# Will this change to a Trainium2 kernel pass its check?

The kernel runs 3 model parts in a row (falcon3, mt5d, qwen306) on the 8 cores of one Trainium2 chip. It is written with Tile and Bass and kept as a source tree under src/, which a build step joins into one file. The check builds it, runs it in the instruction-level simulator with the race detector on, and compares the outputs with a reference. The source before the change passes.

## The change

~~~diff
--- a/src/common/norms.py
+++ b/src/common/norms.py
@@ -16,29 +16,43 @@
     def __init__(self, k, tiles, tokens, dim, sq, gained, factor):
         self.k, self.tiles, self.tokens, self.dim = k, tiles, tokens, dim
         self.sq, self.gained, self.factor, self.read = sq, gained, factor, None
-    def begin(self, x, gain, after):
+    def begin(self, x, gain, after, out=None):
         k = self.k
+        r = self.tiles // 2
+        out = self.gained if out is None else out
+        k.V.wait(after)
+        wide = k.c.col(gain).unsqueeze(3).to_broadcast([128, r, 2, self.tokens])
+        split = "p (r m) n -> p r m n"
+        self.ready = k.V.up(k.dve.tensor_tensor(out[:].rearrange(split, m=2), x.rearrange(split, m=2), wide, ALU.mult))
         k.A.wait(after, self.read)
         self.squares = k.A.up(k.act.activation(self.sq[:], x, ACT.Square))
-        k.V.wait(after)
-        r = self.tiles // 2
-        wide = k.c.col(gain).unsqueeze(3).to_broadcast([128, r, 2, self.tokens])
-        split = "p (r m) n -> p r m n"
-        self.ready = k.V.up(k.dve.tensor_tensor(self.gained[:].rearrange(split, m=2), x.rearrange(split, m=2), wide, ALU.mult))
-    def end(self, bank, out, warming=None):
+        k.section.uses("V", out, k.c.cols)
+    def sums(self, bank, column=None):
         k, n = self.k, self.tokens
-        if warming:
-            warm(k, *warming)
         k.P.wait(self.squares)
         for i in range(self.tiles):
             mm = k.pe.matmul(bank[:, 0:n], k.c.ones[:], self.sq[:, i, :], start=i == 0, stop=i == self.tiles - 1)
+        if column is not None:
+            for i in range(self.tiles):
+                mm = k.pe.matmul(bank[0:n, 64:65], self.sq[:, i, :], k.c.ones[:, 0:1], start=False, stop=i == self.tiles - 1, skip_group_check=True)
         self.read = k.P.up(mm)
-        factor = rsqrt(k, self.factor[:], bank[:, 0:n], self.dim, self.read)
+        k.section.uses("P", self.sq, k.c.ones)
+        k.section.uses("A", bank, k.c.eps)
+        return self.read
+    def factors(self, bank, column=None):
+        k, n = self.k, self.tokens
+        mark = self.sums(bank, column)
+        done = rsqrt(k, self.factor[:], bank[:, 0:n], self.dim, mark)
+        if column is not None:
+            done = rsqrt(k, column, bank[0:n, 64:65], self.dim, mark)
+        k.section.uses("V", self.factor)
+        return done
+    def scaled(self, bank, out, warming):
+        k = self.k
+        warm(k, *warming)
+        factor = self.factors(bank)
         m = out.shape[2]
         k.V.wait(factor, self.ready)
-        k.section.uses("P", self.sq, k.c.ones)
-        k.section.uses("V", self.gained, self.factor, k.c.cols)
-        k.section.uses("A", bank, k.c.eps)
         wide = self.factor[:, 0:m].unsqueeze(1).to_broadcast([128, self.tiles, m])
         return k.V.up(k.dve.tensor_tensor(out, self.gained[:, :, 0:m], wide, ALU.mult))
 
--- a/src/mt5d/qkv.py
+++ b/src/mt5d/qkv.py
@@ -1,9 +1,9 @@
-from src.common.kernel import ALU
+from src.common.kernel import ACT, ALU
 from src.common.products import columns, plain
 def begin(k, y0):
     p = k.m
     src = k.f.y0T[:, 0:6, :]
-    p.norm.begin(src, "mt5d_g_a", y0)
+    p.norm.begin(src, "mt5d_g_a", y0, p.h)
     k.G.wait(y0)
     p.x_in = k.G.up(k.pool.tensor_copy(p.x[:], src))
     k.section.uses("AVG", k.f.y0T, p.x)
@@ -11,34 +11,43 @@
     c = k.c
     k.dve.tensor_scalar(k.m.mask[:], c.key_at[:], c.core[:, 0:1], -1.0e30, ALU.is_gt, ALU.mult)
     k.section.uses("V", k.m.mask, c.key_at, c.core)
-def keys_values(k, h):
+def factored(k, out, bank, full, factor):
+    n = out.shape[2]
+    k.V.wait(full, factor)
+    b = k.bank[bank][:, 0:192].rearrange("p (i n) -> p i n", i=6)[:, :, 0:n]
+    return k.V.up(k.dve.tensor_tensor(out, b, k.m.r[:, 0:n].unsqueeze(1).to_broadcast([128, 6, n]), ALU.mult))
+def keys_values(k, factor):
     p = k.m
-    k.P.wait(h, *p.w_in["wk"])
-    full = columns(k, k.bank[6], p.wk, p.h, 6, 6, 32, plain)
-    k.A.wait(full)
-    free = [k.A.up(k.act.copy(p.k[:], k.bank[6][:, 0:192].rearrange("p (i n) -> p i n", i=6)[:, :, 0:24]))]
-    for bank, lo, hi, line, copy in ((7, 0, 512, k.V, k.dve.tensor_copy), (5, 512, 768, k.A, k.act.copy)):
+    k.P.wait(p.norm.ready, *p.w_in["wk"])
+    keys = factored(k, p.k[:], 6, columns(k, k.bank[6], p.wk, p.h, 6, 6, 32, plain), factor)
+    col = p.small[0:32, 15:16]
+    for bank, lo, hi in ((7, 0, 512), (5, 512, 768)):
         b = k.bank[bank]
         k.P.wait(*p.w_in["wv"])
         for j in range(6):
             mm = k.pe.matmul(b[0:32, 0:hi - lo], p.h[:, j, :], p.wv[:, j, lo:hi], start=j == 0, stop=j == 5)
-        line.wait(k.P.up(mm))
-        free.append(line.up(copy(p.v[:, lo:hi], b[0:32, 0:hi - lo])))
+        full = k.P.up(mm)
+        if bank == 7:
+            k.V.wait(full, factor)
+            k.V.up(k.dve.tensor_scalar(p.v[:, lo:hi], b[0:32, 0:hi - lo], col, None, ALU.mult))
+        else:
+            k.A.wait(full, factor)
+            k.A.up(k.act.activation(p.v[:, lo:hi], b[0:32, 0:hi - lo], ACT.Copy, scale=col))
     k.section.uses("P", p.h, p.wk, p.wv)
-    k.section.finish(free[0], p.k)
-    k.section.uses("VA", p.v, k.bank[5], k.bank[6], k.bank[7])
-    return free
+    k.section.finish(keys, p.k)
+    k.section.uses("VA", p.v, p.small, p.r, k.bank[5], k.bank[6], k.bank[7])
 def send(k):
     p = k.m
     k.x.gather(p.k_all[:], p.k[:].rearrange("p i n -> p (i n)"), "R p f -> S p R f")
     for u in range(2):
         k.x.gather(p.v_all[u][:], p.v[12 * u:12 * u + 12, :], "R p f -> S (R p) f", block=u == 1)
-def query(k, name, h, bank):
+def query(k, name, bank, factor=None, sums=None):
     p = k.m
     w = getattr(p, name)
-    k.P.wait(h, *p.w_in[name])
-    k.A.wait(columns(k, k.bank[bank], w, p.h, 6, 6, 32, plain))
-    p.q_in = k.A.up(k.act.copy(p.q[:], k.bank[bank][:, 0:192].rearrange("p (i n) -> p i n", i=6)))
+    if sums is not None:
+        factor = p.norm.factors(k.bank[sums])
+    k.P.wait(p.norm.ready, *p.w_in[name])
+    p.q_in = factored(k, p.q[:], bank, columns(k, k.bank[bank], w, p.h, 6, 6, 32, plain), factor)
     k.section.uses("P", w, p.h)
-    k.section.uses("A", p.q, k.bank[bank])
+    k.section.uses("V", p.q, p.r, k.bank[bank])
 
--- a/src/qwen306/ffn.py
+++ b/src/qwen306/ffn.py
@@ -16,17 +16,21 @@
     k.section.uses("P", parts_in, k.c.ident)
     k.section.uses("VPA", p.x, out, b)
     return k.V.up(k.dve.tensor_tensor(out[:], b[:, 0:128].rearrange("p (i n) -> p i n", i=8), p.x[:], ALU.add))
-def hidden(k, h, banks):
+def hidden(k, sums, bank):
     p = k.q
-    b = [k.bank[i] for i in banks]
-    k.P.wait(h, *p.w_in["gate"], *p.w_in["up"])
-    k.A.wait(columns(k, b[0], p.gate, p.h, 3, 8, 16, plain))
-    act = k.A.up(k.act.activation(p.g[:], b[0][:, 0:48], ACT.Silu))
-    k.V.wait(columns(k, b[1], p.up, p.h, 3, 8, 16, plain), act)
+    b = k.bank[bank]
+    factor = p.norm.factors(k.bank[sums])
+    k.P.wait(p.norm.ready, *p.w_in["gate"], *p.w_in["up"])
+    columns(k, b, p.gate, p.h, 3, 8, 16, plain)
+    k.V.wait(columns(k, b, p.up, p.h, 3, 8, 16, plain, at=48), factor)
+    wide = p.r[:].unsqueeze(1).to_broadcast([128, 6, 16])
+    scaled = k.V.up(k.dve.tensor_tensor(p.g[:].rearrange("p i (m n) -> p (i m) n", n=16), b[:, 0:96].rearrange("p (m n) -> p m n", n=16), wide, ALU.mult))
+    k.A.wait(scaled)
+    act = k.A.up(k.act.activation(p.act[:], p.g[:, 0, :], ACT.Silu))
+    k.V.wait(act)
     k.section.uses("P", p.gate, p.up, p.h, p.hid)
-    k.section.uses("V", p.g, b[1])
-    k.section.uses("A", b[0])
-    return k.V.up(k.dve.tensor_tensor(p.hid[:].rearrange("p m n -> p (m n)"), p.g[:], b[1][:, 0:48], ALU.mult))
+    k.section.uses("V", p.g, p.act, p.r, b)
+    return k.V.up(k.dve.tensor_tensor(p.hid[:].rearrange("p m n -> p (m n)"), p.act[:], p.g[:, 1, :], ALU.mult))
 def rows(k, total_in, banks):
     p, c = k.q, k.c
     k.P.wait(total_in)
--- a/src/qwen306/plan.py
+++ b/src/qwen306/plan.py
@@ -29,6 +29,7 @@
         self.hg = E.take("q_hg", [128, 8, 16], F32, live)
         self.sq = E.take("q_sq", [128, 8, 16], BF16, live)
         self.r = E.take("q_r", [128, 16], F32, live)
+        self.col = E.take("q_col", [16, 1], F32, live)
         self.u, self.usq, self.ur, self.t = (E.take("q_" + n, [128, 48], F32, live) for n in ("u", "usq", "ur", "t"))
         self.q = E.take("q_q", [128, 16, 2], BF16, live)
         self.k = E.take("q_k", [128, 16], BF16, live)
@@ -39,7 +40,8 @@
         self.pT = E.take("q_pT", [128, 5, 32], BF16, live)
         self.mix = E.take("q_mix", [128, 2, 16], BF16, live)
         self.part = [E.take(f"q_part{i}", [128, 128], BF16, live) for i in range(2)]
-        self.g = E.take("q_g", [128, 48], F32, live)
+        self.g = E.take("q_g", [128, 2, 48], F32, live)
+        self.act = E.take("q_act", [128, 48], F32, live)
         self.hid = E.take("q_hid", [128, 3, 16], BF16, live)
         S = a.region("S", 8, 5)
         self.y2T = S.take("q_y2T", [128, 8, 16], F32, (Q_FFN, Q_OUT))
--- a/src/qwen306/qkv.py
+++ b/src/qwen306/qkv.py
@@ -1,7 +1,6 @@
-from src.common import norms
 from src.common.kernel import ACT, ALU
 from src.common.products import added, columns, plain
-from src.qwen306.config import HEAD
+from src.qwen306.config import DIM, EPS, HEAD
 def take_x(k, bank):
     p = k.q
     b = k.bank[bank]
@@ -9,16 +8,23 @@
     first = k.V.up(k.dve.tensor_copy(p.x0[:, 0:6, :], b[:, 0:96].rearrange("p (i n) -> p i n", i=6)))
     k.V.wait(first)
     all_ = k.V.up(k.dve.tensor_copy(p.x0[:, 6:8, :], p.x0[:, 0:2, :]))
-    p.norm.begin(p.x0[:], "qwen306_g_a", all_)
+    p.norm.begin(p.x0[:], "qwen306_g_a", all_, p.h)
     k.G.wait(all_)
     p.x_in = k.G.up(k.pool.tensor_copy(p.x[:], p.x0[:]))
     k.section.uses("P", k.m.next_in, k.c.ident)
     k.section.uses("VAG", p.x0, p.x)
     k.section.uses("V", b)
-def project(k, h):
-    p = k.q
+def project(k, sums):
+    p, c = k.q, k.c
     b, v = k.bank[2], k.bank[3]
-    k.P.wait(h, *p.w_in["wq"], *p.w_in["wk"], *p.w_in["wv"])
+    mark = p.norm.sums(k.bank[sums], column=True)
+    k.V.wait(mark)
+    scale = EPS * HEAD
+    p.s_in = k.V.up(k.dve.tensor_scalar(p.r[:], k.bank[sums][:, 0:16], scale / DIM, scale * EPS, ALU.mult, ALU.add))
+    k.A.wait(p.s_in)
+    k.A.wait(k.A.up(k.act.activation(p.col[:], k.bank[sums][0:16, 64:65], ACT.Ln, bias=c.eps[0:16, :], scale=1.0 / DIM)))
+    k.A.up(k.act.activation(p.col[:], p.col[:], ACT.Exp, scale=-0.5))
+    k.P.wait(p.norm.ready, *p.w_in["wq"], *p.w_in["wk"], *p.w_in["wv"])
     columns(k, b, p.wq, p.h, 2, 8, 16, plain)
     full = columns(k, b, p.wk, p.h, 1, 8, 16, plain, at=32)
     for j in range(8):
@@ -38,9 +44,15 @@
     total = k.P.up(k.pe.matmul(n[:, 0:48], c.ones_f[:], p.usq[:], start=True, stop=True))
     k.P.wait(u)
     half = k.P.up(k.pe.matmul(r[:, 0:48], c.turn[:], p.u[:], start=True, stop=True))
-    factor = norms.rsqrt(k, p.ur[:], n[:, 0:48], HEAD, total)
+    k.V.wait(total, p.s_in)
+    wide = p.r[:].unsqueeze(1).to_broadcast([128, 3, 16])
+    three = "p (h n) -> p h n"
+    sums = k.V.up(k.dve.tensor_tensor(p.ur[:].rearrange(three, h=3), n[:, 0:48].rearrange(three, h=3), wide, ALU.add))
+    k.A.wait(sums)
+    k.A.wait(k.A.up(k.act.activation(p.ur[:], p.ur[:], ACT.Ln, scale=1.0 / HEAD)))
+    factor = k.A.up(k.act.activation(p.ur[:], p.ur[:], ACT.Exp, scale=-0.5))
     k.A.wait(v_full)
-    k.A.up(k.act.copy(p.v[:], k.bank[3][0:16, 0:128]))
+    k.A.up(k.act.activation(p.v[:], k.bank[3][0:16, 0:128], ACT.Copy, scale=p.col[:]))
     k.V.wait(half)
     k.V.wait(k.V.up(k.dve.tensor_scalar(p.t[:], r[:, 0:48], c.head(1, 1), None, ALU.mult)))
     k.V.wait(k.V.up(k.dve.scalar_tensor_tensor(p.t[:], p.u[:], c.head(1, 0), p.t[:], ALU.mult, ALU.add)), factor)
@@ -54,5 +66,5 @@
         pad = k.dve.tensor_copy(p.qpad[:, i::4, 2 * i:2 * i + 2], p.q[:, i::4, :])
     p.pad_in = k.V.up(pad)
     k.section.uses("P", p.usq, p.v, p.qpad, p.qrow, c.turn, c.ones_f)
-    k.section.uses("VA", p.u, p.ur, p.t, p.q, p.k, c.cols, c.eps, k.bank[2], k.bank[3], n, r)
+    k.section.uses("VA", p.u, p.ur, p.t, p.q, p.k, p.r, p.col, c.cols, c.eps, k.bank[2], k.bank[3], n, r)
 
--- a/src/schedule.py
+++ b/src/schedule.py
@@ -50,7 +50,7 @@
     with Section(k):
         wo.squares(k)
         wo.residual(k)
-        k.w.hold(warm(k, 4, 18))
+        k.w.hold(warm(k, 4, 26))
         load.gate_up(k, 1)
     wo.send_squares(k)
     wo.send_residual(k)
@@ -79,25 +79,24 @@
         qkv.begin(k, reduce.add_up(k, 0, 6, 4, k.V))
         qkv.mask(k)
         down.product(k, (13,))
-        h = p.norm.end(k.bank[5], p.h[:])
+        factor = p.norm.factors(k.bank[5], p.small[0:32, 15:16])
         down.product(k, (14, 15))
-        k.section.uses("V", p.h)
+        k.section.uses("VA", p.small)
     with Section(k):
-        qkv.keys_values(k, h)
+        qkv.keys_values(k, factor)
     qkv.send(k)
     down.send(k, 6, 16)
     memory.tail(k)
     with Section(k):
-        qkv.query(k, "wq", h, 4)
+        qkv.query(k, "wq", 4, factor)
         warm(k, 7, 10)
     with Section(k):
         m_load.third(k)
         m_attention.run(k)
         out.add_to_x(k, "wo", 7)
-        p.norm.begin(p.x[:], "mt5d_g_c", p.x_in)
-        h = p.norm.end(k.bank[0], p.h[:], (2, 3))
-        warm(k, 2, 4)
-        qkv.query(k, "wcq", h, 1)
+        p.norm.begin(p.x[:], "mt5d_g_c", p.x_in, p.h)
+        warm(k, 2, 3)
+        qkv.query(k, "wcq", 1, sums=0)
     with Section(k):
         m_load.fourth(k)
         q_load.keys(k)
@@ -106,7 +105,7 @@
         cross.run(k)
         out.add_to_x(k, "wco", 1)
         p.norm.begin(p.x[:], "mt5d_g_m", p.x_in)
-        p.norm.end(k.bank[2], p.hn[:], (3, 3))
+        p.norm.scaled(k.bank[2], p.hn[:], (3, 3))
         k.section.uses("V", p.hn)
     k.x.gather(p.h_all[:], p.hn[:].rearrange("p i n -> p (i n)"), "R p f -> S p R f")
     with Section(k):
@@ -135,11 +134,9 @@
         q_load.values(k, 5, 8)
         q_load.rest(k)
         q_qkv.take_x(k, 4)
-        h = p.norm.end(k.bank[5], p.h[:], (7, 3))
-        warm(k, 7, 3)
-        q_qkv.turn(k, *q_qkv.project(k, h))
+        warm(k, 7, 4)
+        q_qkv.turn(k, *q_qkv.project(k, 5))
         warm(k, 7, 5)
-        k.section.uses("P", p.h)
         full, s2 = q_attention.scores(k)
         done = q_attention.rows(k, full, s2)
         warm(k, 5, 7)
@@ -154,13 +151,10 @@
     m_reduce.send(k)
     with Section(k):
         p.x_in = q_ffn.total(k, p.sum1, 5, p.x)
-        p.norm.begin(p.x[:], "qwen306_g_m", p.x_in)
-        h = p.norm.end(k.bank[6], p.h[:], (7, 2))
+        p.norm.begin(p.x[:], "qwen306_g_m", p.x_in, p.h)
         warm(k, 7, 3)
-        tables(k, SILU)
-        hid = q_ffn.hidden(k, h, (0, 1))
+        hid = q_ffn.hidden(k, 6, 0)
         q_ffn.parts(k, p.down, p.hid, 3, 2, p.part[1], hid, p.w_in["down"])
-        k.section.uses("P", p.h)
         warm(k, 7, 12)
     k.x.to_first(p.sum2[:], lambda r: p.sum2[:, r, :], p.part[1][:])
     with Section(k):
~~~

## Review

The change moves the normalization factor from before the projections to after them. How does src/common/norms.py order the squares, the factor and the gained product before the change?

~~~text
$ cat -n src/common/norms.py | sed -n '1,60p'
1	from src.common.kernel import ACT, ALU
2	from src.common.warm import warm
3	def rsqrt(k, out, total, dim, after):
4	    k.A.wait(after)
5	    k.A.wait(k.A.up(k.act.activation(out, total, ACT.Ln, bias=k.c.eps[0:out.shape[0], :], scale=1.0 / dim)))
6	    return k.A.up(k.act.activation(out, out, ACT.Exp, scale=-0.5))
7	def across(k, out, col, diag, bank, t, after):
8	    c = k.c
9	    k.V.wait(after)
10	    d = k.V.up(k.dve.tensor_scalar(diag[:, t, :], c.ident_f[:], col, None, ALU.mult))
11	    k.P.wait(d)
12	    mm = k.P.up(k.pe.matmul(bank[:, 0:128], c.ones_f[:], diag[:, t, :], start=True, stop=True))
13	    k.A.wait(mm)
14	    return k.A.up(k.act.copy(out, bank[:, 0:128]))
15	class Columns:
16	    def __init__(self, k, tiles, tokens, dim, sq, gained, factor):
17	        self.k, self.tiles, self.tokens, self.dim = k, tiles, tokens, dim
18	        self.sq, self.gained, self.factor, self.read = sq, gained, factor, None
19	    def begin(self, x, gain, after):
20	        k = self.k
21	        k.A.wait(after, self.read)
22	        self.squares = k.A.up(k.act.activation(self.sq[:], x, ACT.Square))
23	        k.V.wait(after)
24	        r = self.tiles // 2
25	        wide = k.c.col(gain).unsqueeze(3).to_broadcast([128, r, 2, self.tokens])
26	        split = "p (r m) n -> p r m n"
27	        self.ready = k.V.up(k.dve.tensor_tensor(self.gained[:].rearrange(split, m=2), x.rearrange(split, m=2), wide, ALU.mult))
28	    def end(self, bank, out, warming=None):
29	        k, n = self.k, self.tokens
30	        if warming:
31	            warm(k, *warming)
32	        k.P.wait(self.squares)
33	        for i in range(self.tiles):
34	            mm = k.pe.matmul(bank[:, 0:n], k.c.ones[:], self.sq[:, i, :], start=i == 0, stop=i == self.tiles - 1)
35	        self.read = k.P.up(mm)
36	        factor = rsqrt(k, self.factor[:], bank[:, 0:n], self.dim, self.read)
37	        m = out.shape[2]
38	        k.V.wait(factor, self.ready)
39	        k.section.uses("P", self.sq, k.c.ones)
40	        k.section.uses("V", self.gained, self.factor, k.c.cols)
41	        k.section.uses("A", bank, k.c.eps)
42	        wide = self.factor[:, 0:m].unsqueeze(1).to_broadcast([128, self.tiles, m])
43	        return k.V.up(k.dve.tensor_tensor(out, self.gained[:, :, 0:m], wide, ALU.mult))
~~~

Lines 19 to 43 of norms.py show that the old factor was ordered by squares and read, and the product by factor and ready at line 38. Where does src/schedule.py place the sections and banks around the changed norms?

~~~text
$ cat -n src/schedule.py | sed -n '1,80p'
1	from src.common.consts import Consts
2	from src.common.exchange import Exchange
3	from src.common.kernel import Kernel
4	from src.common.lines import Section
5	from src.common.norms import Columns
6	from src.common.warm import warm
7	from src.falcon3 import attention, down, ffn, front, load, plan, reduce, wo
8	from src.mt5d import attention as m_attention, cross, ffn as m_ffn, load as m_load, memory, out, plan as m_plan, qkv, reduce as m_reduce
9	from src.qwen306 import attention as q_attention, cache, ffn as q_ffn, load as q_load, plan as q_plan, qkv as q_qkv
10	LN_EXP, SILU, GELU = "natural_log_exp_and_others", "silu_and_others", "gelu_apprx_tanh_and_others"
11	def tables(k, name):
12	    k.act.preload_act_table_set(name)
13	def falcon3(k):
14	    p = k.f
15	    with Section(k):
16	        tables(k, LN_EXP)
17	        k.rank = k.pe.partition_id()
18	        load.x(k)
19	        k.c.make(k)
20	        load.gain(k)
21	        load.turn_rows(k)
22	        k.c.load(k)
23	        k.c.load_core(k)
24	        load.qkv(k)
25	        load.wo(k)
26	        m_load.memory(k)
27	        load.gate_up(k, 0, "gate")
28	        k.c.make_rest(k)
29	        front.run(k, attention.start)
30	        front.own_x(k)
31	        warm(k, 7, 2)
32	        attention.first(k)
33	        k.section.uses("PVAG", *k.c.all)
34	    attention.send(k, 0)
35	    with Section(k):
36	        attention.second(k)
37	    attention.send(k, 1)
38	    with Section(k):
39	        memory.turn(k)
40	        warm(k, 4, 4)
41	        memory.project(k)
42	        warm(k, 4, 10)
43	    for t in range(2):
44	        with Section(k):
45	            if t == 0:
46	                k.w.hold_sent(p.mix[1])
47	                load.gate_up(k, 0, "up")
48	            wo.run(k, t)
49	        wo.send(k, t)
50	    with Section(k):
51	        wo.squares(k)
52	        wo.residual(k)
53	        k.w.hold(warm(k, 4, 18))
54	        load.gate_up(k, 1)
55	    wo.send_squares(k)
56	    wo.send_residual(k)
57	    with Section(k):
58	        ffn.start(k, 0)
59	    with Section(k):
60	        ffn.start(k, 1)
61	        for group in (2, 3):
62	            load.gate_up(k, group)
63	        load.down(k)
64	        ffn.finish(k, lambda: tables(k, SILU))
65	        down.first(k)
66	        down.product(k, (4, 5))
67	        k.G.wait(p.down_in[7])
68	    memory.send(k)
69	    down.send(k, 0, 6)
70	def mt5d(k):
71	    p = k.m
72	    with Section(k):
73	        tables(k, LN_EXP)
74	        down.product(k, range(6, 13))
75	        k.w.hold(k.f.tile_in[9])
76	        m_load.first(k)
77	        m_load.second(k)
78	    with Section(k):
79	        qkv.begin(k, reduce.add_up(k, 0, 6, 4, k.V))
80	        qkv.mask(k)
~~~

The change to schedule.py puts factors on bank 5 while keys_values, in the next Section, also writes bank 5. The hazards are bank 5, the small column 15, p.h and p.r reuse, and the start=False column. The printed lines leave open what a Section enforces between the sums on bank 5 and the values on bank 5. Line 4 of schedule.py names src/common/lines.py as its home. What do uses, finish and the exit of a Section wait for?

~~~text
$ cat -n src/common/lines.py | sed -n '1,80p'
1	class Counter:
2	    def __init__(self, k, name):
3	        self.sem, self.n, self.base = k.tc.alloc_semaphore(name), 0, 0
4	        k.counters.append(self)
5	    def up(self, ins, by=1):
6	        ins.then_inc(self.sem, by)
7	        self.n += by
8	        return self, self.n
9	class Line(Counter):
10	    def __init__(self, k, eng, name):
11	        super().__init__(k, name)
12	        self.eng, self.seen, self.name = eng, {}, name
13	    def wait(self, *marks):
14	        for m in marks:
15	            if m is None:
16	                continue
17	            who, n = m
18	            if n > who.base and n > self.seen.get(who, 0):
19	                self.eng.wait_ge(who.sem, n - who.base)
20	                self.seen[who] = n
21	class Section:
22	    def __init__(self, k):
23	        self.k, self.done, self.rest = k, {}, {}
24	    def __enter__(self):
25	        for c in self.k.counters:
26	            c.base = c.n
27	        self.body = self.k.tc.tile_critical(done=self.done)
28	        self.body.__enter__()
29	        self.k.section = self
30	        return self
31	    def finish(self, mark, *tensors):
32	        who, n = mark
33	        self.done.setdefault((who.sem, n - who.base), []).extend(t[:] for t in tensors)
34	    def uses(self, engines, *tensors):
35	        for t in tensors:
36	            self.rest.setdefault(id(t), (t, set()))[1].update(engines)
37	    def __exit__(self, *exc):
38	        if exc[0] is None:
39	            for c in self.k.counters:
40	                if c.n > c.base:
41	                    self.finish((c, c.n))
42	            for t, engines in self.rest.values():
43	                lines = [getattr(self.k, e) for e in engines]
44	                lines = [c for c in lines if c.n > c.base]
45	                assert lines, f"no engine of {engines} has a mark here: {t.name}"
46	                for c in lines:
47	                    self.finish((c, c.n), t)
48	        self.k.section = None
49	        return self.body.__exit__(*exc)
~~~

Lines 24 to 31 of lines.py reset every base at Section entry, so marks of earlier Sections no longer wait; the handover rests on tile_critical. How does src/common/kernel.py create the engines' lines?

~~~text
$ cat -n src/common/kernel.py | sed -n '1,70p'
1	import concourse.bass as bass
2	from concourse import mybir
3	from src.common.arena import BF16, Arena
4	from src.common.lines import Line
5	from src.common.stream import Batch, Stream
6	ACT = mybir.ActivationFunctionType
7	ALU = mybir.AluOpType
8	X = mybir.AxisListType.X
9	ds = bass.ds
10	class Kernel:
11	    def __init__(self, tc, ins, outs):
12	        self.tc, self.nc, self.ins, self.outs = tc, tc.nc, ins, outs
13	        self.counters, self.section = [], None
14	        nc = tc.nc
15	        self.P, self.A, self.V, self.G, self.S = (Line(self, e, n) for e, n in (
16	            (nc.tensor, "pe"), (nc.scalar, "act"), (nc.vector, "dve"), (nc.gpsimd, "pool"), (nc.sync, "sp")))
17	        self.pe, self.act, self.dve, self.pool, self.sp = nc.tensor, nc.scalar, nc.vector, nc.gpsimd, nc.sync
18	        self.arena = Arena(nc)
19	        self.bank = self.arena.bank
20	        self.w = Stream(self)
21	        self.batch = [Batch(self, f"c{i}", e) for i, e in enumerate((nc.scalar, nc.scalar, nc.gpsimd))]
22	        self.y0_all = nc.dram_tensor("y0_all", [256, 2048], BF16)
23	        self.y1_all = nc.dram_tensor("y1_all", [192, 768], BF16)
24	        self.tail_all = nc.dram_tensor("tail_all", [256, 384], BF16)
~~~

The changed src/schedule.py puts the squares sums of project on bank 5 while project uses banks 2 and 3. Which banks does turn use, which engine reads each, and what was its order before the change?

~~~text
$ cat -n src/qwen306/qkv.py | sed -n '1,60p'
1	from src.common import norms
2	from src.common.kernel import ACT, ALU
3	from src.common.products import added, columns, plain
4	from src.qwen306.config import HEAD
5	def take_x(k, bank):
6	    p = k.q
7	    b = k.bank[bank]
8	    k.V.wait(added(k, b, lambda s: k.m.next_in[:, s, :], 96))
9	    first = k.V.up(k.dve.tensor_copy(p.x0[:, 0:6, :], b[:, 0:96].rearrange("p (i n) -> p i n", i=6)))
10	    k.V.wait(first)
11	    all_ = k.V.up(k.dve.tensor_copy(p.x0[:, 6:8, :], p.x0[:, 0:2, :]))
12	    p.norm.begin(p.x0[:], "qwen306_g_a", all_)
13	    k.G.wait(all_)
14	    p.x_in = k.G.up(k.pool.tensor_copy(p.x[:], p.x0[:]))
15	    k.section.uses("P", k.m.next_in, k.c.ident)
16	    k.section.uses("VAG", p.x0, p.x)
17	    k.section.uses("V", b)
18	def project(k, h):
19	    p = k.q
20	    b, v = k.bank[2], k.bank[3]
21	    k.P.wait(h, *p.w_in["wq"], *p.w_in["wk"], *p.w_in["wv"])
22	    columns(k, b, p.wq, p.h, 2, 8, 16, plain)
23	    full = columns(k, b, p.wk, p.h, 1, 8, 16, plain, at=32)
24	    for j in range(8):
25	        mm = k.pe.matmul(v[0:16, 0:128], p.h[:, j, :], p.wv[:, j, :], start=j == 0, stop=j == 7)
26	    v_full = k.P.up(mm)
27	    k.section.uses("P", p.wq, p.wk, p.wv, p.h)
28	    return full, v_full
29	def turn(k, full, v_full):
30	    p, c = k.q, k.c
31	    b, n, r = k.bank[2], k.bank[4], k.bank[5]
32	    k.A.wait(full)
33	    sq = k.A.up(k.act.activation(p.usq[:], b[:, 0:48], ACT.Square))
34	    k.V.wait(sq)
35	    k.dve.tensor_scalar(p.u[:, 0:32], b[:, 0:32], c.head(0, 0), None, ALU.mult)
36	    u = k.V.up(k.dve.tensor_scalar(p.u[:, 32:48], b[:, 32:48], c.head(0, 1), None, ALU.mult))
37	    k.P.wait(sq)
38	    total = k.P.up(k.pe.matmul(n[:, 0:48], c.ones_f[:], p.usq[:], start=True, stop=True))
39	    k.P.wait(u)
40	    half = k.P.up(k.pe.matmul(r[:, 0:48], c.turn[:], p.u[:], start=True, stop=True))
41	    factor = norms.rsqrt(k, p.ur[:], n[:, 0:48], HEAD, total)
42	    k.A.wait(v_full)
43	    k.A.up(k.act.copy(p.v[:], k.bank[3][0:16, 0:128]))
44	    k.V.wait(half)
45	    k.V.wait(k.V.up(k.dve.tensor_scalar(p.t[:], r[:, 0:48], c.head(1, 1), None, ALU.mult)))
46	    k.V.wait(k.V.up(k.dve.scalar_tensor_tensor(p.t[:], p.u[:], c.head(1, 0), p.t[:], ALU.mult, ALU.add)), factor)
47	    for g in range(2):
48	        q = k.dve.tensor_tensor(p.q[:, :, g], p.t[:, 16 * g:16 * g + 16], p.ur[:, 16 * g:16 * g + 16], ALU.mult)
49	    q = k.V.up(q)
50	    p.k_in = k.V.up(k.dve.tensor_tensor(p.k[:], p.t[:, 32:48], p.ur[:, 32:48], ALU.mult))
51	    k.V.wait(q, p.zeroed)
52	    k.dve.tensor_copy(p.qrow[:, :, 0:8], p.q[:].rearrange("p (j i) g -> p j (i g)", j=4))
53	    for i in range(4):
54	        pad = k.dve.tensor_copy(p.qpad[:, i::4, 2 * i:2 * i + 2], p.q[:, i::4, :])
55	    p.pad_in = k.V.up(pad)
56	    k.section.uses("P", p.usq, p.v, p.qpad, p.qrow, c.turn, c.ones_f)
57	    k.section.uses("VA", p.u, p.ur, p.t, p.q, p.k, c.cols, c.eps, k.bank[2], k.bank[3], n, r)
~~~

In src/qwen306/qkv.py lines 31 to 40, turn overwrites bank 5 only after waits on u and sq, which follow the new reads of bank 5 in V and A order. Line 27 of lines.py hands the map done to tile_critical, whose meaning those lines did not show. Where do the docs explain done of tile_critical?

~~~text
$ grep -rnE 'done=|act_table|activation table|table set|start=False|pending|zero region' docs
(library or docs, not printed)
~~~

docs/trainium-docs/programming-models/02-tile.md lines 118 to 160 were named for done, and 02-psum.md line 124 for the zero region, which spans the whole bank for each quadrant written. How are tiles ordered between Sections?

~~~text
$ cat -n docs/trainium-docs/programming-models/02-tile.md | sed -n '116,170p'
(library or docs, not printed)
~~~

The first 80 lines of schedule.py did not give the code of the second half of qwen306. How do lines 155 to 200 order the final Sections and build the two norms?

~~~text
$ cat -n src/schedule.py | sed -n '155,200p'
155	    with Section(k):
156	        p.x_in = q_ffn.total(k, p.sum1, 5, p.x)
157	        p.norm.begin(p.x[:], "qwen306_g_m", p.x_in)
158	        h = p.norm.end(k.bank[6], p.h[:], (7, 2))
159	        warm(k, 7, 3)
160	        tables(k, SILU)
161	        hid = q_ffn.hidden(k, h, (0, 1))
162	        q_ffn.parts(k, p.down, p.hid, 3, 2, p.part[1], hid, p.w_in["down"])
163	        k.section.uses("P", p.h)
164	        warm(k, 7, 12)
165	    k.x.to_first(p.sum2[:], lambda r: p.sum2[:, r, :], p.part[1][:])
166	    with Section(k):
167	        y2 = q_ffn.total(k, p.sum2, 3, p.y2T)
168	        q_ffn.rows(k, y2, (5, 6))
169	    m_reduce.store(k)
170	    q_ffn.store(k)
171	def run(tc, ins, outs):
172	    k = Kernel(tc, ins, outs)
173	    k.c = Consts(k)
174	    k.f, k.m, k.q = plan.Plan(k.arena), m_plan.Plan(k.arena), q_plan.Plan(k.arena)
175	    f, m, q = k.f, k.m, k.q
176	    m.norm = Columns(k, 6, 32, 768, m.sq, m.hg, m.r)
177	    q.norm = Columns(k, 8, 16, 1024, q.sq, q.hg, q.r)
178	    k.turner = cache.Turner(k)
179	    into = (*f.mix_all, *f.x1_all, f.ssq_all, f.x1_own, f.part_in, m.k_all, *m.v_all, m.ck_all, m.cv_all, m.h_all, m.part_in, m.next_in, q.sum1, q.sum2)
180	    k.x = Exchange(k, 22, [t[:] for t in into] + [t[:, :] for t in (k.y0_all, k.y1_all, k.tail_all)])
181	    with tc.manual_schedule():
182	        falcon3(k)
183	        mt5d(k)
184	        qwen306(k)
185	    k.x.close()
~~~

Tile orders a later Section by the counts that uses lists, per tile: factors lists p.r under V alone, yet ACT writes it, and V in lines 78 to 84 of schedule.py has no wait for it. Line 18 of lines.py then drops the mark factor. Does down.product make any V or P wait cover ACT?

~~~text
$ cat -n src/falcon3/down.py | sed -n '1,60p'
1	from src.common.tokens import pairs
2	def move(k, i, b, full):
3	    p = k.f
4	    line, copy = (k.V, k.dve.tensor_copy) if i % 2 else (k.A, k.act.copy)
5	    line.wait(full)
6	    for at, n in ((0, 24), (24, 8)):
7	        src = b[:, 8 * at:8 * at + 8 * n].rearrange("p (s n) -> p s n", s=8)
8	        last = copy(p.part[:, :, 32 * i + at:32 * i + at + n], src)
9	    p.bank_free[i % 4] = line.up(last)
10	def matmul(k, i, j):
11	    p = k.f
12	    k.P.wait(p.hid_in[j], p.down_in[j])
13	    return k.pe.matmul(k.bank[i % 4][:, 0:256], p.down[:, j, pairs(i)], p.hid[:, j, :], start=j == 0, stop=j == 7)
14	def first(k):
15	    p = k.f
16	    k.P.wait(*(p.bank_free[i] for i in range(4)))
17	    for j in range(8):
18	        for i in range(4):
19	            mm = matmul(k, i, j)
20	            if j == 7:
21	                move(k, i, k.bank[i], k.P.up(mm))
22	    k.section.uses("P", p.down)
23	    k.section.uses("VA", p.part)
24	def product(k, tiles):
25	    p = k.f
26	    for i in tiles:
27	        k.P.wait(p.bank_free[i % 4])
28	        for j in range(8):
29	            mm = matmul(k, i, j)
30	        p.tile_in[i] = k.P.up(mm)
31	        move(k, i, k.bank[i % 4], p.tile_in[i])
32	    k.section.uses("P", p.down, p.hid)
33	    k.section.uses("VA", p.part)
34	    for i in tiles:
35	        k.section.uses("V" if i % 2 else "A", k.bank[i % 4])
36	def send(k, lo, hi, block=False):
37	    p = k.f
38	    k.x.scatter(p.part_in[:, :, 32 * lo:32 * hi], p.part[:, :, 32 * lo:32 * hi], "R p S f -> S p R f", block)
~~~

The route from ACT to the first V read of p.r may also run through bank 4 or y0T of src/mt5d/reduce.py or src/falcon3/reduce.py. schedule.py line 7 imports reduce from src.falcon3 and line 79 calls add_up with k.V. Which engine marks does add_up make?

~~~text
$ cat -n src/falcon3/reduce.py | sed -n '1,40p'
1	from src.common.arena import BF16
2	def add_up(k, lo, hi, bank, line):
3	    p, c = k.f, k.c
4	    n = 32 * (hi - lo)
5	    b = k.bank[bank]
6	    for s in range(8):
7	        k.pe.matmul(b[:, 0:n], c.ident[:], p.part_in[:, s, 32 * lo:32 * hi], start=s == 0, stop=False)
8	    x1 = p.x1_own[:].rearrange("p r f -> p (r f)")
9	    mm = k.pe.matmul(b[:, 0:n], c.ident[:], x1[:, 32 * lo:32 * hi], start=False, stop=True)
10	    line.wait(k.P.up(mm))
11	    copy = k.act.copy if line is k.A else k.dve.tensor_copy
12	    k.section.uses("P", p.part_in, p.x1_own, c.ident)
13	    k.section.uses("VA", p.y0T, b)
14	    return line.up(copy(p.y0T[:, lo:hi, :], b[:, 0:n].rearrange("p (i n) -> p i n", n=32)))
15	def rows(k, banks, after):
16	    p, c = k.f, k.c
17	    k.P.wait(*after)
18	    for h in range(2):
19	        b = k.bank[banks[h]].bitcast(BF16)
20	        for j in range(8):
21	            full = k.pe.transpose(b[0:32, 128 * j:128 * j + 128], p.y0T[:, 8 * h + j, :], c.ident[:])
22	        src = b[0:32, 0:1024].rearrange("p (c m n) -> p c m n", c=4, m=2)
23	        dst = p.y0r[:, 1024 * h:1024 * h + 1024].rearrange("p (c n m) -> p c m n", c=4, m=2)
24	        line, copy = (k.A, k.act.copy) if h else (k.V, k.dve.tensor_copy)
25	        line.wait(k.P.up(full))
26	        line.up(copy(dst, src))
27	    k.section.uses("P", p.y0T, c.ident)
28	    k.section.uses("VA", p.y0r, k.bank[banks[0]], k.bank[banks[1]])
29	def send(k):
30	    k.x.to_first(k.y0_all[:, :], lambda r: k.y0_all[32 * r:32 * r + 32, :], k.f.y0r[:])
31	def store(k):
32	    got = k.y0_all[:, :].rearrange("(r j) d -> r j d", r=8)
33	    k.sp.dma_start(out=k.outs[0][0:192, :].rearrange("(r j) d -> r j d", r=8), in_=got[:, 0:24, :], cond=k.is_first)
34	    k.sp.dma_start(out=k.outs[0][192:256, :].rearrange("(r j) d -> r j d", r=8), in_=got[:, 24:32, :], cond=k.is_first)
~~~

down.py line 27 gives product 14 and 15 bank_free marks of tiles 10 and 11 from the Section before, and lines 4 and 5 make V wait on PE alone, so no ACT wait appears there. Who touches bank 6 before keys_values, and does the Section of schedule.py lines 78 to 84?

~~~text
$ grep -rnE 'bank\[6\]|bank\[[a-z]|add_up\(|product\(|warm\(k, 6' src
src/schedule.py:66:        down.product(k, (4, 5))
src/schedule.py:74:        down.product(k, range(6, 13))
src/schedule.py:79:        qkv.begin(k, reduce.add_up(k, 0, 6, 4, k.V))
src/schedule.py:81:        down.product(k, (13,))
src/schedule.py:83:        down.product(k, (14, 15))
src/schedule.py:114:        b = reduce.add_up(k, 6, 16, 4, k.A)
src/schedule.py:158:        h = p.norm.end(k.bank[6], p.h[:], (7, 2))
src/qwen306/attention.py:7:    b, n = k.bank[6], k.bank[7]
src/qwen306/attention.py:21:    b = k.bank[6]
src/qwen306/attention.py:51:    k.section.uses("AV", p.small, k.bank[0], o, k.bank[6])
src/qwen306/ffn.py:4:    b = k.bank[bank]
src/qwen306/ffn.py:14:    b = k.bank[bank]
src/qwen306/ffn.py:21:    b = [k.bank[i] for i in banks]
src/qwen306/ffn.py:34:        b = k.bank[banks[h]]
src/qwen306/ffn.py:41:    k.section.uses("VA", p.y2r, *(k.bank[i] for i in banks))
src/qwen306/cache.py:10:            ps = k.bank[bank].bitcast(BF16)
src/qwen306/cache.py:18:        k.section.uses("VA", p.kT, *(k.bank[i] for i in banks))
src/qwen306/qkv.py:7:    b = k.bank[bank]
src/common/warm.py:4:        mm = k.pe.matmul(k.bank[bank][:], k.c.zero[:, 0:128], k.c.zero[:], start=True, stop=True)
src/common/warm.py:5:    k.section.uses("P", k.c.zero, k.bank[bank])
src/mt5d/reduce.py:6:    b = k.bank[banks[0]]
src/mt5d/reduce.py:9:    b = k.bank[banks[1]].bitcast(BF16)
src/mt5d/reduce.py:17:    k.section.uses("V", p.x, k.bank[banks[0]])
src/mt5d/reduce.py:18:    k.section.uses("A", k.bank[banks[1]])
src/mt5d/memory.py:8:        b = k.bank[bank].bitcast(BF16)
src/mt5d/memory.py:14:    k.section.uses("VA", k.bank[6], k.bank[7])
src/mt5d/memory.py:18:    b = k.bank[6]
src/mt5d/memory.py:26:        b = k.bank[bank]
src/mt5d/memory.py:32:    k.section.uses("VA", p.ck, p.cv, p.cv2, k.bank[5], k.bank[6], k.bank[7])
src/mt5d/attention.py:8:    b = k.bank[g]
src/mt5d/attention.py:20:    k.V.wait(k.V.up(k.dve.tensor_tensor(p.s[g][:].rearrange("p (u r n) -> p r u n", u=2, r=8), k.bank[g][:, 0:192].rearrange(split, r=8, u=2),
src/mt5d/attention.py:41:    b = k.bank[6]
src/mt5d/qkv.py:17:    full = columns(k, k.bank[6], p.wk, p.h, 6, 6, 32, plain)
src/mt5d/qkv.py:19:    free = [k.A.up(k.act.copy(p.k[:], k.bank[6][:, 0:192].rearrange("p (i n) -> p i n", i=6)[:, :, 0:24]))]
src/mt5d/qkv.py:21:        b = k.bank[bank]
src/mt5d/qkv.py:29:    k.section.uses("VA", p.v, k.bank[5], k.bank[6], k.bank[7])
src/mt5d/qkv.py:40:    k.A.wait(columns(k, k.bank[bank], w, p.h, 6, 6, 32, plain))
src/mt5d/qkv.py:41:    p.q_in = k.A.up(k.act.copy(p.q[:], k.bank[bank][:, 0:192].rearrange("p (i n) -> p i n", i=6)))
src/mt5d/qkv.py:43:    k.section.uses("A", p.q, k.bank[bank])
src/mt5d/out.py:7:    k.V.wait(columns(k, k.bank[bank], w, p.mix, 6, 6, 32), p.x_in)
(62 lines in all)
~~~

down.py and reduce.py showed V waiting on PE marks alone in that Section. The grep shows bank 6 only in memory.py before keys_values among the printed lines. Lines 166 to 169 of 02-tile.md leave true values of done to the kernel. Does src/common/stream.py let the wk wait carry an ACT mark newer than the factor?

~~~text
$ cat -n src/common/stream.py | sed -n '1,45p'
1	from src.common.lines import Counter
2	DEPTH = 4
3	class Stream:
4	    def __init__(self, k):
5	        self.k, self.line = k, k.S
6	        self.slots = [Counter(k, f"w{i}") for i in range(DEPTH)]
7	        self.i = 0
8	    def load(self, tensor, dst, src):
9	        slot = self.slots[self.i % DEPTH]
10	        self.i += 1
11	        self.line.wait((slot, slot.n))
12	        mark = slot.up(self.line.eng.dma_start(out=dst, in_=src), 16)
13	        self.k.section.finish(mark, tensor)
14	        return mark
15	    def hold(self, *marks):
16	        self.line.wait(*marks)
17	    def hold_sent(self, tensor):
18	        sp = self.line.eng
19	        sp.clobber_nop([sp.lower_ap(tensor[:])])
20	        self.k.section.uses("P", tensor)
21	    def hold_for(self, *tensors):
22	        sp = self.line.eng
23	        sp.keepalive_nop([sp.lower_ap(t[:]) for t in tensors])
24	        self.k.section.uses("P", *tensors)
25	class Batch:
26	    def __init__(self, k, name, engine):
27	        self.k, self.count, self.tensors, self.engine = k, Counter(k, name), {}, engine
28	    def load(self, tensor, dst, src):
29	        self.count.up(self.engine.dma_start(out=dst, in_=src), 16)
30	        self.tensors[id(tensor)] = tensor
31	    def close(self):
32	        mark = (self.count, self.count.n)
33	        self.k.section.finish(mark, *self.tensors.values())
34	        return mark
~~~

stream.py lines 8 to 14 give weight marks on DMA counters with no ACT mark. factors lists p.r only under V, while rsqrt writes it on ACT, and the Section of schedule.py lines 78 to 84 has no V wait on that write. The question for the run is whether the detector reports m_r.

## Verdict

1. The change moves the norm factor behind the projections; keys_values no longer consumes a scaled h.
2. Before, norms.py line 38 made V wait for factor in the same Section, so listing self.factor under V (line 40) was true.
3. Now factors runs rsqrt on ACT and lists p.r under V alone. In schedule.py lines 78 to 84, V waits for y0 and for PE in down.move (down.py line 5); product 14 and 15 ask on PE for marks of tiles 10 and 11, neither above its base. None of these lines puts ACT's Exp into p.r before V's last count.
4. In keys_values, factor lies at or below the base, so lines.py line 18 skips it. Tile waits for p.r only at V's count. The first V read of p.r, for p.k, waits for PE on bank 6, p.h and wk, with no ACT wait. p.small is listed under VA, but is read later.
5. Closed: bank 5 values wait for ACT by the bank listing; turn's bank 5 write waits for u and sq (qkv.py lines 37 to 39); the column sums use cleared bits (02-psum.md line 124).
6. The m_r race weighs most: data race.

Forecast: data race.

## The check

~~~text
tile_stack_falcon3_mt5d_qwen306.py: 41 modules, 1731 lines
E   concourse.bass_interp.WorkerRaceCondition: Worker process crashed during simulation: 1 (exit code 1), 2 (exit code 1), 5 (exit code 1), 6 (exit code 1), 7 (exit code 1)
E   Worker 1 raised bass_rust.RaceCondition: Single-core race (core 0)
E   READ(timed_kernel/m_r_200) without proper synchronization with prior op WRITE(timed_kernel/m_r_200) which is Activation instruction #79, but this READ is only synchronized with Activation instructions through #77.
E   Prior Instruction I-1799 : ACT Activation wait:S[act]>=43 out=[dt.float32@timed_kernel/m_r_200_set:[[32, 128], [1, 32]]] in=[dt.float32@timed_kernel/m_r_200_set:[[32, 128], [1, 32]], 0, -0.5, 0] func=ActivationFunctionType.Exp  update:S[act]++1 layer=timed_kernel
E   Current Instruction I-1868 : DVE TensorTensor wait:S[dve]>=64 out=[dt.bfloat16@timed_kernel/m_k_205_set:[[144, 128], [1, 144]]] in=[dt.float32@bank6_set:[[512, 128], [32, 6], [1, 24]], dt.float32@timed_kernel/m_r_200_set:[[32, 128], [0, 6], [1, 24]]] op=AluOpType.mult  update:S[dve]++1 layer=timed_kernel
E   Prior WRITE AP: PhysicalAccessPattern(ap=[[32, 128], [1, 32]], offset=0, dtype=dt.float32, dynamic_ap_info=None, memref='timed_kernel/m_r_200', memsetref='timed_kernel/m_r_200_set', shape_register=None, bass_ap=None)
E   Current READ AP: PhysicalAccessPattern(ap=[[32, 128], [0, 6], [1, 24]], offset=0, dtype=dt.float32, dynamic_ap_info=None, memref='timed_kernel/m_r_200', memsetref='timed_kernel/m_r_200_set', shape_register=None, bass_ap=None)
E   Shadow view of prior WRITE:1168
E   Shadow view of current READ:1205
E   Prior Instruction Traceback:
E     File "test_sim_stack_falcon3_mt5d_qwen306.py", line 1161, in test_tile_stack_falcon3_mt5d_qwen306
E       _rtest()
E     File "test_sim_stack_falcon3_mt5d_qwen306.py", line 867, in test_tile_stack_falcon3_mt5d_qwen306
E       _ret = tile_stack_falcon3_mt5d_qwen306_kernel(tc, ins, outs)
E     File "src/main.py:6, in tile_stack_falcon3_mt5d_qwen306_kernel
E       schedule__run(tc, ins, outs)
E     File "src/schedule.py:177, in schedule__run
E       schedule__mt5d(k)
E     File "src/schedule.py:82, in schedule__mt5d
E       factor = p.norm.factors(k.bank[5], p.small[0:32, 15:16])
E     File "src/common/norms.py:45, in factors
E       done = common_norms__rsqrt(k, self.factor[:], bank[:, 0:n], self.dim, mark)
E     File "src/common/norms.py:6, in common_norms__rsqrt
E       return k.A.up(k.act.activation(out, out, common_kernel__ACT.Exp, scale=-0.5))
E   Current Instruction Traceback:
E     File "test_sim_stack_falcon3_mt5d_qwen306.py", line 1161, in test_tile_stack_falcon3_mt5d_qwen306
E       _rtest()
E     File "test_sim_stack_falcon3_mt5d_qwen306.py", line 867, in test_tile_stack_falcon3_mt5d_qwen306
E       _ret = tile_stack_falcon3_mt5d_qwen306_kernel(tc, ins, outs)
E     File "src/main.py:6, in tile_stack_falcon3_mt5d_qwen306_kernel
E       schedule__run(tc, ins, outs)
E     File "src/schedule.py:177, in schedule__run
E       schedule__mt5d(k)
E     File "src/schedule.py:86, in schedule__mt5d
E       mt5d_qkv__keys_values(k, factor)
E     File "src/mt5d/qkv.py:22, in mt5d_qkv__keys_values
E       keys = mt5d_qkv__factored(k, p.k[:], 6, common_products__columns(k, k.bank[6], p.wk, p.h, 6, 6, 32, common_products__plain), factor)
E     File "src/mt5d/qkv.py:18, in mt5d_qkv__factored
E       return k.V.up(k.dve.tensor_tensor(out, b, k.m.r[:, 0:n].unsqueeze(1).to_broadcast([128, 6, n]), common_kernel__ALU.mult))
E   caused by RuntimeError: in instruction I-1868: OpDebugInfo(OpDebugInfoData { op_name: None, tensorizer_id: None, filename: Some("tile_stack_falcon3_mt5d_qwen306.py"), lineno: Some(1192), bass_funcname: Some("mt5d_qkv__factored"), kernel_name: Some("test_tile_stack_falcon3_mt5d_qwen306:timed_kernel"), 
E   (The other workers' errors are in this exception's `raised`, and on stderr.)
1 failed
~~~

## Finding the cause

The run answers the question: the detector reports m_r, with the ACT Exp of norms.py line 6 as the write and the DVE product of src/mt5d/qkv.py line 18 as the read. What remains to be found out is whether listing the factor tile under ACT as well as V restores the order across the Section boundary and lets the kernel pass.

The message names a DVE read of m_r (I-1868, src/mt5d/qkv.py line 18, for m_k) that is synchronized with Activation only through instruction 77, while the ACT Exp writing m_r (I-1799, norms.py line 6) is instruction 79. The write belongs to factors, called at schedule.py line 82; the read belongs to keys_values at line 86, in the next Section. There the mark factor is not above its base, so lines.py line 18 adds no wait, and Tile relies on the listed counts. The changed factors lists self.factor under V alone. Before the change, end made V wait for factor, so V's count covered the write; now V in that Section has no such wait, and its last count says nothing of the Exp.

~~~diff
--- a/src/common/norms.py
+++ b/src/common/norms.py
@@ -45,7 +45,7 @@
         done = rsqrt(k, self.factor[:], bank[:, 0:n], self.dim, mark)
         if column is not None:
             done = rsqrt(k, column, bank[0:n, 64:65], self.dim, mark)
-        k.section.uses("V", self.factor)
+        k.section.uses("VA", self.factor)
         return done
     def scaled(self, bank, out, warming):
         k = self.k
~~~

The first DVE read of m_r in keys_values now also waits for ACT's final count of the preceding Section, so the reported race should be gone. The other Sections that call factors have ACT and V marks, so the listing is valid there. The check likely passes.

~~~text
tile_stack_falcon3_mt5d_qwen306.py: 41 modules, 1731 lines
Relative error of output 0 in the simulator: 4.502e-03
Relative error of output 1 in the simulator: 7.206e-03
Relative error of output 2 in the simulator: 7.350e-03
1 passed
~~~

## Why

In src/common/norms.py, the changed factors writes m_r on ACT through rsqrt but listed the tile under V alone. The Section at lines 78 to 84 of src/schedule.py, as changed, no longer holds a V wait for that write, and in the next Section line 18 of src/common/lines.py drops the mark factor because it is not above the base. The DVE product in factored of src/mt5d/qkv.py then read m_r. The detector's RaceCondition named this read as synchronized with Activation only through #77, while the Exp was #79. Changing that listing from V to VA was the sole edit, and the check passed.

In these versions, listing m_r under V alone held where V had waited in the same Section for ACT's write and failed where it had not, while listing it under both V and ACT held.

Read before the verdict: src/common/norms.py:1-60, src/schedule.py:1-80, src/common/lines.py:1-80, src/common/kernel.py:1-70, src/qwen306/qkv.py:1-60, docs/trainium-docs/programming-models/02-tile.md:116-170, src/schedule.py:155-200, src/falcon3/down.py:1-60, src/falcon3/reduce.py:1-40, src/common/stream.py:1-45.
